# Will this change to a Trainium2 kernel pass its check?

The kernel runs 3 model parts in a row (retnet, t5enc, opt) on the 8 cores of one Trainium2 chip. It is written with Tile and Bass and kept as a source tree under src/, which a build step joins into one file. The check builds it, runs it in the instruction-level simulator with the race detector on, and compares the outputs with a reference. The source before the change passes.

## The change

~~~diff
--- a/src/common/costs.py
+++ b/src/common/costs.py
@@ -5,5 +5,5 @@
 EVACUATE = 1400
 SEND = 2600
 PER_COLUMN = 11.5
-PACE = 9000
+PACE = 4000
 
--- a/src/common/env.py
+++ b/src/common/env.py
@@ -10,9 +10,10 @@
         self.tc, self.nc, self.ins, self.outs = tc, tc.nc, ins, outs
         self.arena = Arena(tc, ctx, sbuf, banks)
         self.consts = self.vectors = self.stream = self.exchange = self.results = None
-        self.turn, self.in_partial = 0, False
+        self.turn, self.in_partial, self.t5_done = 0, False, False
         self.now = 0.0
         self.last = None
+        self.fabric = 0.0
     def tile(self, area, shape, dtype=BF, name=None):
         return self.arena.tile(area, shape, dtype, name)
     def bank(self, area, shape=(128, 512), dtype=F32, name=None):
--- a/src/common/exchange.py
+++ b/src/common/exchange.py
@@ -1,3 +1,5 @@
+from math import prod
+from src.common.costs import PER_COLUMN, SEND
 from src.common.dims import CORES, J, KT, P
 from src.common.env import BF, F32
 GROUPS = [list(range(CORES))]
@@ -9,6 +11,7 @@
 GATHER_ROWS = "R p m t -> S (R p) m t"
 class Exchange:
     def __init__(self, env, ctx):
+        self.env = env
         tile = lambda name, shape, dtype=BF: env.tile(name, shape, dtype)
         self.features = [tile(f"h_{c}", [P, KT * ROW]) for c in range(CHUNKS)]
         self.parts = [tile(f"met_{c}", [P, J, CORES, TOKENS]) for c in range(CHUNKS)]
@@ -22,6 +25,8 @@
         self.slots = dict(zip(names, self.cc.sems))
     def send(self, dst, src, slot, **pattern):
         inc = self.cc.remote_dma_broadcast_einops(dst, src, remote_sem=self.slots[slot], **pattern)
+        columns = prod(src.shape[1:]) / (CORES if "rearrange" in pattern else 1)
+        self.env.fabric = max(self.env.fabric, self.env.now + SEND / 2) + PER_COLUMN * columns
         self.cc.wait_inc(self.slots[slot], inc, acquire=[dst])
     def feature_view(self, place):
         return place.cut(self.features[place.buffer][:], KT, place.pad)
--- a/src/common/residual.py
+++ b/src/common/residual.py
@@ -2,17 +2,17 @@
 from src.common.costs import EVACUATE
 from src.common.dims import J, P
 from src.common.env import ALU, BF
-from src.common.weave import Soon, until
+from src.common.weave import Soon
 def send_gained(env, place, x, gain, j, chunk):
     out = env.tile(f"send_{place.slot}", [P, chunk.size], BF)
     env.nc.vector.tensor_scalar(out[:], x, env.vectors.column(gain, j), None, ALU.mult)
     env.exchange.gather(place, j, out[:])
 def send(env, place, x, gain, eps, chunk):
-    for j in range(J):
+    for j in range(J - 1):
         send_gained(env, place, x[:, j, :], gain, j, chunk)
-    arrival = env.now + project.arrival(chunk)
     scale = yield from send_squares(env, place, x, eps, chunk)
-    yield until(env, arrival)
+    send_gained(env, place, x[:, J - 1, :], gain, J - 1, chunk)
+    yield project.arrival(chunk)
     return scale
 def send_squares(env, place, x, eps, chunk, kind="s"):
     tiles = stats.squares(env, x, chunk)
@@ -23,10 +23,11 @@
     yield Soon(project.arrival(chunk))
     for j in range(J):
         project.add(env, after[:, j, :], before[:, j, :], project.collect(env, place, j))
-        send_gained(env, place, after[:, j, :], gain, j, chunk)
-        yield Soon(0)
-    arrival = env.now + project.arrival(chunk)
+        if j < J - 1:
+            send_gained(env, place, after[:, j, :], gain, j, chunk)
+            yield Soon(0)
     scale = yield from send_squares(env, place, after[:], eps, chunk)
-    yield until(env, arrival)
+    send_gained(env, place, after[:, J - 1, :], gain, J - 1, chunk)
+    yield project.arrival(chunk)
     return scale
 
--- a/src/common/stream.py
+++ b/src/common/stream.py
@@ -17,6 +17,7 @@
     uses: int = USES
     section: Any = None
     slow: int = 1
+    when: Any = staticmethod(lambda: True)
     def __post_init__(self):
         self.size = 2 * prod(self.source.shape[1:])
 class WeightStream:
@@ -48,13 +49,13 @@
             pass
     def pace(self):
         env = self.env
-        if env.now < self.next or not (load := self.issue()):
+        if env.now < max(self.next, env.fabric) or not (load := self.issue()):
             return
-        self.next = max(self.next, env.now - PACE) + PACE * load.slow * load.size / MIB
+        self.next = env.now + PACE * load.slow * load.size / MIB
         dep = mybir.DependencyInfo(mybir.DependencyClass.Sync, mybir.DependencyReason.DATA)
         env.tc.add_manual_dep(load.section, env.last.ins.name, dep, reason="pace of the loads")
     def hurry(self):
-        self.env.now = max(self.env.now, self.next)
+        self.env.now = max(self.env.now, self.next, self.env.fabric)
         before = self.next
         self.pace()
         return self.next != before
@@ -67,7 +68,7 @@
                 self.asides.remove(entry)
                 load.tile = place()
                 return self.begin(load)
-        if not self.waiting or (at := self.find(self.waiting[0])) is None:
+        if not self.waiting or not self.waiting[0].when() or (at := self.find(self.waiting[0])) is None:
             return None
         load = self.waiting.pop(0)
         load.at = at
--- a/src/common/vectors.py
+++ b/src/common/vectors.py
@@ -3,11 +3,11 @@
 class Vectors:
     def __init__(self, env, groups):
         self.env, self.at, self.tiles, self.bf16, self.rows, self.groups = env, {}, [], [], [], groups
-    def load(self):
+    def load(self, queue):
         raw, n, g = self.env.tile("vector_rows", [P, P], BF), 0, len(self.rows)
         for names, view in self.groups[g]:
             count = view.shape[0] // len(names)
-            self.env.nc.scalar.dma_start(out=raw[n : n + view.shape[0], :], in_=view)
+            queue.dma_start(out=raw[n : n + view.shape[0], :], in_=view)
             for name in names:
                 self.at[name] = g, n
                 n += count
--- a/src/layout.py
+++ b/src/layout.py
@@ -61,6 +61,7 @@
 for _areas in (_parts, _early, *(areas for areas, _ in _layers)):
     SBUF |= _areas
 LOWS = [_layers[0][1], max(_layers[0][1], _layers[1][1]), _layers[1][1]]
+LOW_LATE = _layers[2][1]
 BANKS = {
     "lin": (0, 1, 2),
     "wide": (2, 1, 4),
@@ -71,9 +72,14 @@
     "turned": (6, 1, 1),
     "small": (7, 1, 1),
 }
-def add_loads(stream, ins):
-    for loads, low in zip((retnet.loads(ins), t5enc.loads(ins), opt.loads(ins)), LOWS):
+def add_loads(stream, ins, t5_done):
+    for loads, low in zip((retnet.loads(ins), t5enc.loads(ins)), LOWS):
         stream.add(loads, low)
+    loads = opt.loads(ins)
+    stream.add(loads[: opt.EARLY], LOWS[-1])
+    for load in loads[opt.EARLY :]:
+        load.when = t5_done
+    stream.add(loads[opt.EARLY :], LOW_LATE)
 def vectors(ins):
     return [retnet.vectors(ins) + t5enc.vectors(ins), *opt.vectors(ins)]
 
--- a/src/main.py
+++ b/src/main.py
@@ -35,7 +35,7 @@
         env.consts = Consts(env)
         env.consts.epsilons(env, layout.EPSILONS)
         env.stream = WeightStream(env, env.arena.pool, layout.LIMIT)
-        layout.add_loads(env.stream, ins)
+        layout.add_loads(env.stream, ins, lambda: env.t5_done)
         env.vectors = Vectors(env, layout.vectors(ins))
         env.exchange, env.results = Exchange(env, ctx), Results(env)
         schedule.run(env)
--- a/src/opt/layer.py
+++ b/src/opt/layer.py
@@ -2,7 +2,7 @@
 from src.common.dims import J, P
 from src.common.env import BF, F32
 from src.common.exchange import Place
-from src.common.weave import Soon, until
+from src.common.weave import Soon
 from src.opt import attention, config, mlp, norm, qkv
 from src.opt.mask import Mask
 class Layers:
@@ -18,10 +18,12 @@
             self.folded[key].put(h, c.size)
         centred = env.tile(f"opt_centred_{c.index}", [P, J, c.size], F32)
         for j in range(J):
-            stream.send_centred(j, f"opt{i}.g_{which}", centred)
-        arrival = env.now + project.arrival(c)
+            stream.centre(j, centred)
+            if j < J - 1:
+                stream.send(j, f"opt{i}.g_{which}", centred)
         scale = yield from residual.send_squares(env, stream.place, centred[:], config.EPS, c, "v")
-        yield until(env, arrival)
+        stream.send(J - 1, f"opt{i}.g_{which}", centred)
+        yield project.arrival(c)
         return h, scale
     def attend(self, i, h, scale, stream, c):
         env, folded = self.env, self.folded[i, "a"]
--- a/src/opt/norm.py
+++ b/src/opt/norm.py
@@ -31,10 +31,10 @@
         v = self.env.nc.vector
         sums = total(self.env, self.sums, self.chunk)
         v.scalar_tensor_tensor(self.mean[:], sums, 1.0 / D, self.mean[:], ALU.mult, ALU.add)
-    def send_centred(self, j, gain, centred):
-        env, v = self.env, self.env.nc.vector
-        v.tensor_tensor(centred[:, j, :], self.x[:, j, :], self.mean[:], ALU.subtract)
-        send_gained(env, self.place, centred[:, j, :], gain, j, self.chunk)
+    def centre(self, j, centred):
+        self.env.nc.vector.tensor_tensor(centred[:, j, :], self.x[:, j, :], self.mean[:], ALU.subtract)
+    def send(self, j, gain, centred):
+        send_gained(self.env, self.place, centred[:, j, :], gain, j, self.chunk)
 class Folded:
     def __init__(self, env, norm_bias, tiles):
         self.env, self.columns = env, env.tile("opt_folded", [P, tiles], F32)
--- a/src/opt/plan.py
+++ b/src/opt/plan.py
@@ -23,6 +23,7 @@
     ("opt_mask32", 512, 1),
 ]
 UP_PIECES = [256] * 4
+EARLY = 4
 def loads(ins):
     out = []
     for i in range(config.LAYERS):
--- a/src/retnet/layer.py
+++ b/src/retnet/layer.py
@@ -8,21 +8,19 @@
     def __init__(self, env):
         self.env = env
         self.rows = {config.CHUNKS[0]: inputs.load_blocks(env, config.CHUNKS[0])}
-        env.vectors.load()
+        env.vectors.load(env.nc.scalar)
         self.angle_rows = tables.load_angles(env)
         env.stream.start()
         env.vectors.turn()
         self.angles, self.fade, self.core = None, None, None
         self.keys, self.values, self.mixed = [], [], set()
     def prepare(self):
-        env = self.env
-        self.angles = tables.angles(env, self.angle_rows)
-        self.core = env.nc.gpsimd.partition_id()
-        self.fade = tables.fade(env)
-        env.consts.more(env)
+        self.core = self.env.nc.gpsimd.partition_id()
+        self.fade = tables.fade(self.env)
+        self.env.consts.more(self.env)
     def more_vectors(self):
         for _ in self.env.vectors.groups[1:]:
-            self.env.vectors.load()
+            self.env.vectors.load(self.env.nc.gpsimd)
         yield 20_000
         for _ in self.env.vectors.groups[1:]:
             self.env.vectors.turn()
@@ -33,10 +31,11 @@
         yield lambda: len(self.keys) == c.index
         rows = self.rows.get(c) or inputs.load_blocks(env, c)
         scale = yield from inputs.turn(env, h, c, rows)
+        self.angles = self.angles or tables.angles(env, self.angle_rows)
+        cos, sin = tables.scaled_angles(env, self.angles[c], stats.along_rows(env, scale, c), c)
+        q, k, val, gate = yield from qkvg.run(env, h, scale, cos, sin, c)
         if self.fade is None:
             self.prepare()
-        cos, sin = tables.scaled_angles(env, self.angles[c], stats.along_rows(env, scale, c), c)
-        q, k, val, gate = yield from qkvg.run(env, h, scale, cos, sin, c)
         self.keys.append(k)
         self.values.append(val)
         res = inputs.own_features(env, c, self.core)
--- a/src/retnet/plan.py
+++ b/src/retnet/plan.py
@@ -15,11 +15,12 @@
         (f"ret_cols_{c}", 32, 4),
     ]
 AREAS = [
-    Shared([*_line(0, 3), *_line(1, 6)], [("trig_rows", 1536, 2), ("fade_gap", 3072, 1)]),
+    *_line(0, 3),
+    Shared(_line(1, 6), [("trig_rows", 1536, 2)]),
     ("ret_fade", 3072, 1),
     Shared([("ret_gated", 1024, 2)], [("ret_own", 512, 3)]),
     ("ret_bn", 32, 4),
-    Shared([("ret_turn", 1536, 4)], [("x_junk", 4096, 1)]),
+    Shared([("ret_turn", 1536, 4)], [("x_junk", 4096, 1)], [("fade_gap", 3072, 1)]),
 ]
 EARLY = [("x_rows", 4096, 3)]
 def loads(ins):
--- a/src/t5enc/layer.py
+++ b/src/t5enc/layer.py
@@ -8,7 +8,7 @@
 class Layer:
     def __init__(self, env, may_load):
         self.env, self.bias, self.keys, self.values = env, Bias(env, may_load), [], []
-        self.attended = set()
+        self.attended, self.left = set(), len(config.CHUNKS)
     def line(self, c, before, hand_over):
         env, place = self.env, Place(c, c.index, c.index)
         h = env.exchange.feature_view(place)
@@ -23,6 +23,8 @@
         res = env.tile(f"res_{c.index}", [P, J, c.size], F32)
         scale = yield from residual.add_and_send(env, place, before, res, "t5.g_m", config.EPS, c)
         yield from mlp.run(env, h, scale, place, c)
+        self.left -= 1
+        env.t5_done = self.left == 0
         yield Soon(project.arrival(c))
         out = env.tile(f"out_{c.index}", [P, J, c.size], BF)
         for j in range(J):
~~~

## Review

The change moves the late optimiser loads to LOW_LATE and shares fade_gap with ret_turn. How does src/layout.py place the areas, the limits and the three low marks of the weight stream?

~~~text
$ cat -n src/layout.py | sed -n '1,80p'
1	from src.common.arena import stack
2	from src.opt import plan as opt
3	from src.opt.config import EPS as OPT_EPS
4	from src.retnet import plan as retnet
5	from src.t5enc import plan as t5enc
6	from src.t5enc.config import EPS as T5_EPS
7	LIMIT = 212_800
8	EPSILONS = (T5_EPS, OPT_EPS)
9	_COMMON = [
10	    ("zeros", 1024, 1),
11	    ("ones", 256, 1),
12	    ("ones32", 512, 1),
13	    ("ident", 256, 1),
14	    ("ident32", 512, 1),
15	    ("flip", 256, 1),
16	    ("flip32", 512, 1),
17	    ("vector_rows", 256, 2),
18	    ("vectors_0", 96, 1),
19	    ("vectors_1", 256, 1),
20	    ("vectors_2", 256, 1),
21	    ("exact_0", 64, 1),
22	    ("exact_1", 128, 1),
23	    ("exact_2", 128, 1),
24	    ("eps", 32, 2),
25	    ("dev_rows_0", 768, 1),
26	    ("dev_rows_2", 768, 1),
27	    ("stat_rows_0", 1536, 1),
28	    ("stat_rows_1", 1536, 1),
29	    ("stat_rows_2", 1536, 1),
30	    ("stat_row", 1536, 2),
31	    ("square_0", 1536, 1),
32	    ("square_1", 1536, 1),
33	    ("root", 64, 6),
34	    ("column_0", 32, 1),
35	    ("column_1", 32, 1),
36	    ("top", 32, 16),
37	    ("diag", 512, 2),
38	    ("scale_0", 1536, 1),
39	    ("scale_1", 1536, 1),
40	    ("send_0", 768, 2),
41	    ("send_1", 768, 2),
42	    ("send_2", 384, 2),
43	    ("rows_out_0", 512, 3),
44	    ("rows_out_1", 512, 3),
45	    ("out_0", 1536, 1),
46	    ("out_1", 1536, 1),
47	    ("res_0", 3072, 1),
48	    ("res_1", 3072, 1),
49	    ("h_0", 12416, 1),
50	    ("h_1", 12416, 1),
51	    ("met_0", 12288, 1),
52	    ("met_1", 12288, 1),
53	]
54	_PARTS = [("part_0", 6144, 1), ("part_1", 6144, 1)]
55	SBUF, _at = stack(0, *_COMMON)
56	_parts, _end = stack(_at, *_PARTS)
57	_early, _early_end = stack(_at, *retnet.EARLY)
58	assert _early_end <= _end
59	_layers = [stack(_end, *areas) for areas in (retnet.AREAS, t5enc.AREAS, opt.AREAS)]
60	assert _layers[2][1] <= stack(_end, *t5enc.BEFORE_OPT)[1]
61	for _areas in (_parts, _early, *(areas for areas, _ in _layers)):
62	    SBUF |= _areas
63	LOWS = [_layers[0][1], max(_layers[0][1], _layers[1][1]), _layers[1][1]]
64	BANKS = {
65	    "lin": (0, 1, 2),
66	    "wide": (2, 1, 4),
67	    "ret_scores": (2, 1, 2),
68	    "ret_mix": (4, 1, 2),
69	    "t5_scores": (2, 2, 2),
70	    "opt_scores": (2, 1, 4),
71	    "turned": (6, 1, 1),
72	    "small": (7, 1, 1),
73	}
74	def add_loads(stream, ins):
75	    for loads, low in zip((retnet.loads(ins), t5enc.loads(ins), opt.loads(ins)), LOWS):
76	        stream.add(loads, low)
77	def vectors(ins):
78	    return [retnet.vectors(ins) + t5enc.vectors(ins), *opt.vectors(ins)]
~~~

The change adds a condition named when to the loads and alters pace and hurry. How does src/common/stream.py find a place and issue a load?

~~~text
$ cat -n src/common/stream.py | sed -n '1,80p'
1	from dataclasses import dataclass
2	from math import prod
3	from typing import Any
4	from concourse import mybir
5	from src.common.costs import PACE
6	from src.common.env import BF
7	USES = 2
8	MIB = 8192
9	SEMAPHORES = 8
10	@dataclass
11	class Load:
12	    name: str
13	    source: Any
14	    tile: Any = None
15	    at: int = 0
16	    size: int = 0
17	    uses: int = USES
18	    section: Any = None
19	    slow: int = 1
20	    def __post_init__(self):
21	        self.size = 2 * prod(self.source.shape[1:])
22	class WeightStream:
23	    def __init__(self, env, pool, high):
24	        self.env, self.pool, self.high = env, pool, high
25	        self.low, self.lows = high, {}
26	        self.waiting, self.live, self.loads, self.asides = [], [], {}, []
27	        self.next = 0.0
28	        self.done_sems = [env.tc.alloc_semaphore(f"load_{i}") for i in range(SEMAPHORES)]
29	        self.begun = 0
30	    def add(self, loads, low):
31	        for load in loads:
32	            assert load.name not in self.loads, load.name
33	            self.loads[load.name] = load
34	            self.lows[load.name] = low
35	            self.waiting.append(load)
36	    def find(self, load):
37	        low, size = self.lows[load.name], load.size
38	        if not self.live:
39	            return low
40	        head, tail = self.live[0].at, self.live[-1].at + self.live[-1].size
41	        if tail > head:
42	            if tail + size <= self.high:
43	                return tail
44	            return low if low + size <= head else None
45	        return tail if tail + size <= head else None
46	    def start(self):
47	        while self.issue():
48	            pass
49	    def pace(self):
50	        env = self.env
51	        if env.now < self.next or not (load := self.issue()):
52	            return
53	        self.next = max(self.next, env.now - PACE) + PACE * load.slow * load.size / MIB
54	        dep = mybir.DependencyInfo(mybir.DependencyClass.Sync, mybir.DependencyReason.DATA)
55	        env.tc.add_manual_dep(load.section, env.last.ins.name, dep, reason="pace of the loads")
56	    def hurry(self):
57	        self.env.now = max(self.env.now, self.next)
58	        before = self.next
59	        self.pace()
60	        return self.next != before
61	    def aside(self, load, place, when):
62	        self.asides.append((load, place, when))
63	    def issue(self):
64	        for entry in self.asides:
65	            load, place, when = entry
66	            if when():
67	                self.asides.remove(entry)
68	                load.tile = place()
69	                return self.begin(load)
70	        if not self.waiting or (at := self.find(self.waiting[0])) is None:
71	            return None
72	        load = self.waiting.pop(0)
73	        load.at = at
74	        self.live.append(load)
75	        load.tile = self.pool.tile(list(load.source.shape), BF, name=load.name.replace(".", "_"), offset=at)
76	        return self.begin(load)
77	    def begin(self, load):
78	        env, done = self.env, self.done_sems[self.begun % len(self.done_sems)]
79	        self.begun += 1
80	        with env.tc.tile_critical(name="load", done={(done, 16): [load.tile]}) as load.section:
~~~

Those lines gave the placement (LOWS at line 63) and the stream's ring search (find at lines 36 to 45). Hazards: LOW_LATE weights over live T5 areas; fade_gap over ret_turn; the delayed last gather losing its cross-core order; loads that never issue. The change delays the last send of a norm until after the squares. How does the current order of the squares and the J gathers stand in src/common/residual.py?

~~~text
$ cat -n src/common/residual.py | sed -n '1,31p'
1	from src.common import project, stats
2	from src.common.costs import EVACUATE
3	from src.common.dims import J, P
4	from src.common.env import ALU, BF
5	from src.common.weave import Soon, until
6	def send_gained(env, place, x, gain, j, chunk):
7	    out = env.tile(f"send_{place.slot}", [P, chunk.size], BF)
8	    env.nc.vector.tensor_scalar(out[:], x, env.vectors.column(gain, j), None, ALU.mult)
9	    env.exchange.gather(place, j, out[:])
10	def send(env, place, x, gain, eps, chunk):
11	    for j in range(J):
12	        send_gained(env, place, x[:, j, :], gain, j, chunk)
13	    arrival = env.now + project.arrival(chunk)
14	    scale = yield from send_squares(env, place, x, eps, chunk)
15	    yield until(env, arrival)
16	    return scale
17	def send_squares(env, place, x, eps, chunk, kind="s"):
18	    tiles = stats.squares(env, x, chunk)
19	    yield Soon(EVACUATE)
20	    row = stats.sum_rows(env, tiles, chunk)
21	    return stats.Scale(env, env.exchange.gather_rows(place, row[:], kind), eps, chunk)
22	def add_and_send(env, place, before, after, gain, eps, chunk):
23	    yield Soon(project.arrival(chunk))
24	    for j in range(J):
25	        project.add(env, after[:, j, :], before[:, j, :], project.collect(env, place, j))
26	        send_gained(env, place, after[:, j, :], gain, j, chunk)
27	        yield Soon(0)
28	    arrival = env.now + project.arrival(chunk)
29	    scale = yield from send_squares(env, place, after[:], eps, chunk)
30	    yield until(env, arrival)
31	    return scale
~~~

The collect before the gathers matters. What do collect, add and arrival in src/common/project.py read and wait for?

~~~text
$ cat -n src/common/project.py | sed -n '1,38p'
1	from src.common.costs import EVACUATE, PER_COLUMN, SEND
2	from src.common.dims import CORES, J, P
3	from src.common.env import ALU, BF
4	from src.common.evac import copy
5	from src.common.linear import accumulate, tiles_by_feature
6	from src.common.weights import Rows
7	def partial(env, name, moving, per, place, chunk, sums=None):
8	    weight, n = Rows(env.stream, name, len(moving), per), chunk.size
9	    yield from env.stream.wait(weight.names)
10	    if env.in_partial:
11	        yield lambda: not env.in_partial
12	    env.in_partial, parts = True, []
13	    for j in range(J):
14	        out = env.tile(f"part_{j}", [P, CORES, n], BF)
15	        yield from tiles_by_feature(
16	            env, "wide", weight, moving, range(j, J * CORES, J), n,
17	            lambda m, bank: copy(env, out[:, m // J, :], bank),
18	        )
19	        env.exchange.swap(place, j, out[:])
20	        parts.append(out)
21	    env.stream.done(*weight.names)
22	    if sums:
23	        yield EVACUATE
24	        sums(parts)
25	    env.in_partial = False
26	def arrival(chunk):
27	    return EVACUATE + SEND + PER_COLUMN * chunk.size
28	def collect(env, place, j):
29	    parts = env.exchange.part_view(place, j)
30	    bank = env.bank("wide")
31	    out = bank[:, 0 : place.n]
32	    accumulate(env, out, [(env.consts.ident[:], parts[:, r, :]) for r in range(CORES)])
33	    return out
34	def add(env, out, before, total, bias=None):
35	    if bias is None:
36	        env.nc.vector.tensor_tensor(out, total, before, ALU.add)
37	    else:
38	        env.nc.vector.scalar_tensor_tensor(out, total, bias, before, ALU.add, ALU.add)
~~~

The low mark of the late loads is the end of the optimiser areas. Which loads stand before and after index EARLY, and which areas does src/opt/plan.py declare?

~~~text
$ cat -n src/opt/plan.py | sed -n '1,39p'
1	from src.common.weights import by_columns, by_rows, rows
2	from src.opt import config
3	def _line(c):
4	    return [
5	        (f"opt_q_{c}", 768, 1),
6	        (f"opt_k_{c}", 768, 2),
7	        (f"opt_val_{c}", 1024, 2),
8	        (f"opt_mixT_{c}", 768, 1),
9	        (f"opt_hid_{c}", 3072, 1),
10	        (f"opt_mean_{c}", 768, 1),
11	        (f"opt_centred_{c}", 1536, 1),
12	        (f"opt_out_{c}", 768, 1),
13	        (f"opt_res_{c}", 1536, 1),
14	    ]
15	AREAS = [
16	    *_line(0),
17	    *_line(1),
18	    ("opt_exp", 768, 5),
19	    ("opt_turned", 3072, 1),
20	    ("opt_pre", 768, 3),
21	    ("opt_folded", 32, 3),
22	    ("opt_mask", 256, 1),
23	    ("opt_mask32", 512, 1),
24	]
25	UP_PIECES = [256] * 4
26	def loads(ins):
27	    out = []
28	    for i in range(config.LAYERS):
29	        w = {k.removeprefix("opt_w_"): v[i] for k, v in ins.items() if k.startswith("opt_w_")}
30	        for name in ("q", "k", "v"):
31	            out += by_columns(f"opt{i}.{name}", w[name], [256])
32	        out += by_rows(f"opt{i}.o", w["o"], 2)
33	        out += by_columns(f"opt{i}.up", w["up"], UP_PIECES)
34	        out += by_rows(f"opt{i}.down", w["down"], 2)
35	    return out
36	def vectors(ins):
37	    layers = range(config.LAYERS)
38	    group = lambda *names: [([f"opt{i}.{n}" for i in layers], rows(ins[f"opt_{n}"], "l (k p) -> (l k) p")) for n in names]
39	    return group("g_a", "b_q", "b_k", "b_v", "b_o", "g_m", "b_up", "b_down"), group("b_a", "b_m")
~~~

The flag t5_done is set before the last part of the T5 line. Which areas does src/t5enc/plan.py declare, and which of them reach past the end of the optimiser areas?

~~~text
$ cat -n src/t5enc/plan.py | sed -n '1,18p'
1	from src.common.weights import by_columns, by_rows, rows
2	def _line(c):
3	    return [(f"t5_q_{c}", 1536, 1), (f"t5_k_{c}", 1536, 1), (f"t5_val_{c}", 1536, 1), (f"t5_mixT_{c}", 1536, 1)]
4	BEFORE_OPT = [("t5_bias", 2816, 4), *_line(0), *_line(1), ("t5_exp", 1536, 3), ("t5_turned", 9216, 1)]
5	AREAS = [*BEFORE_OPT, ("t5_hid_0", 3840, 1), ("t5_hid_1", 3840, 1), ("t5_pre", 1536, 4)]
6	GATE_PIECES = [256, 256, 128]
7	def loads(ins):
8	    w = {k.removeprefix("t5enc_w_"): v for k, v in ins.items() if k.startswith("t5enc_w_")}
9	    out = []
10	    for name in ("q", "k", "v"):
11	        out += by_columns(f"t5.{name}", w[name], [256])
12	    out += by_rows("t5.o", w["o"], 2)
13	    gate, up = by_columns("t5.gate", w["gate"], GATE_PIECES), by_columns("t5.up", w["up"], GATE_PIECES)
14	    for pair in zip(gate, up):
15	        out += pair
16	    return out + by_rows("t5.down", w["down"], 2)
17	def vectors(ins):
18	    return [(["t5.g_a"], rows(ins["t5enc_g_a"])), (["t5.g_m"], rows(ins["t5enc_g_m"]))]
~~~

The change moves fade_gap from one shared area to another. How does src/retnet/plan.py place trig_rows, fade_gap, ret_turn and x_junk?

~~~text
$ cat -n src/retnet/plan.py | sed -n '1,37p'
1	from src.common.arena import Shared
2	from src.common.weights import by_columns, by_rows, rows
3	def _line(c, blocks):
4	    return [
5	        Shared(
6	            [(f"ret_angles_{c}", 768, 2), (f"ret_cos_{c}", 1536, 1), (f"ret_sin_{c}", 1536, 1)],
7	            [(f"ret_faded_{c}", blocks * 768, 1)],
8	            [(f"ret_mixT_{c}", 3072, 1)],
9	        ),
10	        (f"ret_q_{c}", 1536, 1),
11	        (f"ret_k_{c}", 1536, 1),
12	        (f"ret_val_{c}", 3072, 1),
13	        (f"ret_gate_{c}", 3072, 1),
14	        Shared([(f"ret_mix_{c}", 2048, 3)], [(f"ret_hid_{c}", 3072, 1)]),
15	        (f"ret_cols_{c}", 32, 4),
16	    ]
17	AREAS = [
18	    Shared([*_line(0, 3), *_line(1, 6)], [("trig_rows", 1536, 2), ("fade_gap", 3072, 1)]),
19	    ("ret_fade", 3072, 1),
20	    Shared([("ret_gated", 1024, 2)], [("ret_own", 512, 3)]),
21	    ("ret_bn", 32, 4),
22	    Shared([("ret_turn", 1536, 4)], [("x_junk", 4096, 1)]),
23	]
24	EARLY = [("x_rows", 4096, 3)]
25	def loads(ins):
26	    w = {k.removeprefix("retnet_w_"): v for k, v in ins.items() if k.startswith("retnet_w_")}
27	    return (
28	        by_columns("ret.q", w["q"], [256])
29	        + by_columns("ret.k", w["k"], [256])
30	        + by_rows("ret.v", w["v"], 8)
31	        + by_rows("ret.g", w["g"], 8)
32	        + by_rows("ret.o", w["o"], 2)
33	        + by_rows("ret.up", w["up"], 8)
34	        + by_rows("ret.down", w["down"], 2)
35	    )
36	def vectors(ins):
37	    return [(["ret.g_a"], rows(ins["retnet_g_a"])), (["ret.g_m"], rows(ins["retnet_g_m"]))]
~~~

The change takes angles out of prepare, still behind the turn, and moves the fade behind qkvg. In which order does src/retnet/layer.py run these for each chunk?

~~~text
$ cat -n src/retnet/layer.py | sed -n '1,54p'
1	from src.common import output, project, residual, stats
2	from src.common.dims import J, P
3	from src.common.env import BF
4	from src.common.exchange import Place
5	from src.common.weave import Soon
6	from src.retnet import config, inputs, mlp, qkvg, retention, tables
7	class Layer:
8	    def __init__(self, env):
9	        self.env = env
10	        self.rows = {config.CHUNKS[0]: inputs.load_blocks(env, config.CHUNKS[0])}
11	        env.vectors.load()
12	        self.angle_rows = tables.load_angles(env)
13	        env.stream.start()
14	        env.vectors.turn()
15	        self.angles, self.fade, self.core = None, None, None
16	        self.keys, self.values, self.mixed = [], [], set()
17	    def prepare(self):
18	        env = self.env
19	        self.angles = tables.angles(env, self.angle_rows)
20	        self.core = env.nc.gpsimd.partition_id()
21	        self.fade = tables.fade(env)
22	        env.consts.more(env)
23	    def more_vectors(self):
24	        for _ in self.env.vectors.groups[1:]:
25	            self.env.vectors.load()
26	        yield 20_000
27	        for _ in self.env.vectors.groups[1:]:
28	            self.env.vectors.turn()
29	            yield 0
30	    def line(self, c, hand_over):
31	        env, place = self.env, Place(c, c.index, c.index)
32	        h = env.exchange.feature_view(place)
33	        yield lambda: len(self.keys) == c.index
34	        rows = self.rows.get(c) or inputs.load_blocks(env, c)
35	        scale = yield from inputs.turn(env, h, c, rows)
36	        if self.fade is None:
37	            self.prepare()
38	        cos, sin = tables.scaled_angles(env, self.angles[c], stats.along_rows(env, scale, c), c)
39	        q, k, val, gate = yield from qkvg.run(env, h, scale, cos, sin, c)
40	        self.keys.append(k)
41	        self.values.append(val)
42	        res = inputs.own_features(env, c, self.core)
43	        mix = yield from retention.run(env, q, self.keys, self.values, gate, self.fade, c)
44	        self.mixed.add(c)
45	        yield from project.partial(env, "ret.o", [mix[:, e, :] for e in range(config.KV_TILES)], 2, place, c)
46	        scale = yield from residual.add_and_send(env, place, res, res, "ret.g_m", config.EPS, c)
47	        yield from mlp.run(env, h, scale, place, c)
48	        yield Soon(project.arrival(c))
49	        out = env.tile(f"out_{c.index}", [P, J, c.size], BF)
50	        for j in range(J):
51	            project.add(env, out[:, j, :], res[:, j, :], project.collect(env, place, j))
52	        hand_over(out)
53	        yield 40_000
54	        yield from output.deliver(env, out, c, 0, 20_000)
~~~

The fade now runs right after qkvg. Which tiles does src/retnet/qkvg.py hold in ret_turn, and does it use any result of prepare?

~~~text
$ cat -n src/retnet/qkvg.py | sed -n '1,39p'
1	from src.common.dims import KT, P
2	from src.common.env import ACT, ALU, BF, F32
3	from src.common.linear import accumulate, tiles_by_token
4	from src.common.weights import Rows
5	from src.retnet import config
6	def turned(env, name, area, h, cos, sin, chunk):
7	    nc, n = env.nc, chunk.size
8	    yield from env.stream.wait([name])
9	    weight = env.stream.get(name)
10	    banks = []
11	    for first in (0, 1):
12	        banks.append(env.bank("wide"))
13	        pairs = [(weight[:, k, first : config.DK : 2], h[:, k, :]) for k in range(KT)]
14	        accumulate(env, banks[-1][:, 0:n], pairs)
15	    even, odd = banks
16	    out = env.tile(f"{area}_{chunk.index}", [P, 2, n], BF)
17	    for i, (a, b, op) in enumerate(((even, odd, ALU.subtract), (odd, even, ALU.add))):
18	        left, right = env.tile("ret_turn", [P, n], F32), env.tile("ret_turn", [P, n], F32)
19	        nc.vector.tensor_tensor(left[:], a[:, 0:n], cos[:], ALU.mult)
20	        nc.vector.tensor_tensor(right[:], b[:, 0:n], sin[:], ALU.mult)
21	        nc.vector.tensor_tensor(out[:, i, :], left[:], right[:], op)
22	    env.stream.done(name)
23	    yield 0
24	    return out
25	def by_token(env, name, area, h, scale, func, chunk):
26	    weight = Rows(env.stream, name, KT, 8)
27	    out = env.tile(f"{area}_{chunk.index}", [P, len(chunk.blocks), config.DV], BF)
28	    def evacuate(i, block, bank):
29	        env.nc.scalar.activation(out[:, i, :], bank, func, scale=scale[:, i : i + 1])
30	    tokens = lambda block: [h[:, k, block.here] for k in range(KT)]
31	    yield from tiles_by_token(env, "lin", tokens, weight, config.DV, chunk.blocks, evacuate)
32	    env.stream.done(*weight.names)
33	    return out
34	def run(env, h, scale, cos, sin, chunk):
35	    q = yield from turned(env, "ret.q.0", "ret_q", h, cos, sin, chunk)
36	    k = yield from turned(env, "ret.k.0", "ret_k", h, cos, sin, chunk)
37	    val = yield from by_token(env, "ret.v", "ret_val", h, scale, ACT.Copy, chunk)
38	    gate = yield from by_token(env, "ret.g", "ret_gate", h, scale, ACT.Silu, chunk)
39	    return q, k, val, gate
~~~

qkvg uses neither fade nor core. The T5 flag is set after mlp.run. In src/t5enc/layer.py, which T5 tiles are allocated or read after that line?

~~~text
$ cat -n src/t5enc/layer.py | sed -n '1,32p'
1	from src.common import output, project, residual
2	from src.common.dims import J, P
3	from src.common.env import BF, F32
4	from src.common.exchange import Place
5	from src.common.weave import Soon
6	from src.t5enc import attention, config, mlp, qkv
7	from src.t5enc.bias import Bias
8	class Layer:
9	    def __init__(self, env, may_load):
10	        self.env, self.bias, self.keys, self.values = env, Bias(env, may_load), [], []
11	        self.attended = set()
12	    def line(self, c, before, hand_over):
13	        env, place = self.env, Place(c, c.index, c.index)
14	        h = env.exchange.feature_view(place)
15	        scale = yield from residual.send(env, place, before, "t5.g_a", config.EPS, c)
16	        q, k, val = yield from qkv.run(env, h, scale, c)
17	        self.keys.append(k)
18	        self.values.append(val)
19	        yield lambda: len(self.keys) == len(config.CHUNKS) and len(self.attended) == c.index and self.bias.ready()
20	        mix = yield from attention.run(env, self.bias, q, self.keys, self.values, c)
21	        self.attended.add(c)
22	        yield from project.partial(env, "t5.o", [mix[:, i, :] for i in range(mix.shape[1])], 2, place, c)
23	        res = env.tile(f"res_{c.index}", [P, J, c.size], F32)
24	        scale = yield from residual.add_and_send(env, place, before, res, "t5.g_m", config.EPS, c)
25	        yield from mlp.run(env, h, scale, place, c)
26	        yield Soon(project.arrival(c))
27	        out = env.tile(f"out_{c.index}", [P, J, c.size], BF)
28	        for j in range(J):
29	            project.add(env, out[:, j, :], res[:, j, :], project.collect(env, place, j))
30	        hand_over(out)
31	        yield 40_000
32	        yield from output.deliver(env, out, c, 1, 20_000)
~~~

When does src/t5enc/mlp.py read its piece weights, and what does it run before the T5 flag is set?

~~~text
$ cat -n src/t5enc/mlp.py | sed -n '1,27p'
1	from src.common.costs import EVACUATE
2	from src.common.dims import KT, P
3	from src.common.env import ACT, ALU, BF, F32
4	from src.common.linear import accumulate
5	from src.common.project import partial
6	from src.common.weights import Columns
7	from src.t5enc import config, plan
8	def run(env, h, scale, place, chunk):
9	    nc, n = env.nc, chunk.size
10	    gate, up = (Columns(env.stream, f"t5.{w}", plan.GATE_PIECES) for w in ("gate", "up"))
11	    moving = [h[:, k, :] for k in range(KT)]
12	    hidden = env.tile(f"t5_hid_{chunk.index}", [P, config.HIDDEN_TILES, n], BF)
13	    for m in range(config.HIDDEN_TILES):
14	        banks = []
15	        for weight in (gate, up):
16	            yield from env.stream.wait(weight.pieces(m))
17	            bank = env.bank("lin")
18	            accumulate(env, bank[:, 0:n], list(zip(weight.columns(m), moving)))
19	            pre = env.tile("t5_pre", [P, n], F32)
20	            nc.vector.tensor_tensor(pre[:], bank[:, 0:n], scale.line(), ALU.mult)
21	            banks.append(pre)
22	        nc.scalar.activation(banks[0][:], banks[0][:], ACT.Gelu_apprx_tanh)
23	        nc.vector.tensor_tensor(hidden[:, m, :], banks[0][:], banks[1][:], ALU.mult)
24	        yield 0
25	    env.stream.done(*gate.names, *up.names)
26	    yield 2 * EVACUATE
27	    yield from partial(env, "t5.down", [hidden[:, m, :] for m in range(config.HIDDEN_TILES)], 2, place, chunk)
~~~

LOW_LATE enlarges the ring: nine 8192-byte loads likely fit against SEMAPHORES 8 (stream.py 9, 78). What do docs say on reusing a done semaphore?

~~~text
$ grep -rnE 'done=|done sem|same semaphore|semaphore.*(again|reuse|earlier|before|in flight)' docs
(library or docs, not printed)
~~~

The docs named two DMAs in flight on one semaphore as a danger, a self-wait on semaphores that Tile assigns, and done values that count from a section's entry. The search did not settle whether sections on one semaphore wait for each other, so that hazard stays open. Collective internals and src/common/env.py were not opened. Does the changed kernel pass the check?

## Verdict

1. The change moves each norm's last gather behind its squares, fade_gap onto ret_turn, the later vector loads to gpsimd, and late optimiser loads to LOW_LATE, with faster pacing.
2. Gathers: before and now, the swaps collected from the cores (residual.py 24 to 26) precede the last gather. The row gather already depended on all of after, so its position keeps that order.
3. Memory: fade_gap takes 3072 bytes of ret_turn's 4 x 1536, after qkvg's reads; chunk 1 starts once keys is appended, later than prepare. qkvg uses neither fade nor core.
4. LOW_LATE lies over T5 tiles, but t5_done comes after both mlp.run calls, including their down partials. Later T5 lines use out and res, in the common area. EARLY loads keep the T5 end. T5 waits on none of the held loads.
5. Open, and weighing most: the larger ring likely holds nine loads on eight done semaphores (stream.py 9, 78). Tile likely orders sections that share one, because done values count from entry. Likely passes.

Forecast: passes.

## The check

~~~text
tile_stack_retnet_t5enc_opt.py: 48 modules, 1675 lines
Relative error of output 0 in the simulator: 4.509e-03
Relative error of output 1 in the simulator: 6.098e-03
Relative error of output 2 in the simulator: 7.608e-03
1 passed
~~~

## What the pass rests on

The changed kernel passes, as answered. The pass does not show which guard carries it, and it leaves the eight done semaphores open. The largest new freedom is weights placed from LOW_LATE, inside bytes of t5_turned, t5_hid_0 and t5_hid_1. Does the kernel still pass if these loads no longer wait for t5_done?

load.when = t5_done in src/layout.py holds back the optimiser loads after EARLY until both T5 chunks have left mlp.run. Their low mark is the end of the optimiser areas, below the end of the T5 areas, so a wrapped load can lie over t5_hid_0 or t5_hid_1. Without the condition such a load is likely placed while the T5 down projection still has to read the hidden tile. The weight then waits for reads that are traced after it, behind optimiser work that needs the weight, and Tile's scheduler should find a deadlock.

~~~diff
--- a/src/layout.py
+++ b/src/layout.py
@@ -78,7 +78,7 @@
     loads = opt.loads(ins)
     stream.add(loads[: opt.EARLY], LOWS[-1])
     for load in loads[opt.EARLY :]:
-        load.when = t5_done
+        load.when = lambda: True
     stream.add(loads[opt.EARLY :], LOW_LATE)
 def vectors(ins):
     return [retnet.vectors(ins) + t5enc.vectors(ins), *opt.vectors(ins)]
~~~

The build likely stops in Tile's scheduler with a deadlock on a tile slot, with a late optimiser weight and a T5 tile such as t5_hid_1 in the message. If no late load wraps before T5 ends, it passes.

~~~text
tile_stack_retnet_t5enc_opt.py: 48 modules, 1675 lines
Relative error of output 0 in the simulator: 4.509e-03
Relative error of output 1 in the simulator: 6.098e-03
Relative error of output 2 in the simulator: 7.608e-03
1 passed
~~~

The kernel still passed without t5_done, so in this schedule that condition is not what keeps it safe; likely no late load wraps before T5's last hidden reads. The other half of the choice is the low mark itself. Does the kernel still pass if the late weights may lie over the optimiser's own tiles?

LOW_LATE = _layers[2][1] in src/layout.py is the end of the optimiser areas, so the late weights lie above opt_q_0, opt_res_0, opt_mask and the other optimiser tiles. With the mark at _end, where these areas begin, a wrapped weight is placed over tiles that are allocated anew while the weight is unread. Tile then has to order the weight's load after reads that depend on that weight, and the scheduler should report a deadlock, or a read should find another tensor's bytes.

~~~diff
--- a/src/layout.py
+++ b/src/layout.py
@@ -61,7 +61,7 @@
 for _areas in (_parts, _early, *(areas for areas, _ in _layers)):
     SBUF |= _areas
 LOWS = [_layers[0][1], max(_layers[0][1], _layers[1][1]), _layers[1][1]]
-LOW_LATE = _layers[2][1]
+LOW_LATE = _end
 BANKS = {
     "lin": (0, 1, 2),
     "wide": (2, 1, 4),
~~~

The build likely stops in Tile's scheduler with a deadlock on tile slots or releases, naming an optimiser weight and an optimiser tile that share bytes. The 8 cores should never run.

~~~text
tile_stack_retnet_t5enc_opt.py: 48 modules, 1675 lines
E   concourse.bass_interp.DeadlockException: Deadlock detected!
E   Tile opt0_up_0_7360 (needed by I-16740, InstRemoteWaitInc from src/common/stream.py:81) is waiting for a slot of tag 'offset=100000 bytes=8192 bufs=1 align_bytes=32' of pool 'arena' (bufs=1); live tiles on the bytes of that tag's free slots: opt_q_0_7333.
E   Tile lin_7457 (needed by I-7458, InstMatmult from src/common/env.py:27) is waiting for a slot of tag 'offset=0 bytes=2048 bufs=1 align_bytes=32' of pool 'banks' (bufs=1); all of that tag's slots are held by lin_7407.
E   If the tiles on a line above must be live at the same time, raise bufs= for their tag or give some of them another tag.
E   If tiles on the same bytes must be live at the same time, give one of them other bytes, for example with offset= or a larger ring window.
Core 0 deadlocked waiting for tile slot opt0_up_0_7360 (space=SB, bytes=1048576, tag=Some("offset=100000 bytes=8192 bufs=1 align_bytes=32_arena_95")) in I-16740
Core 0 deadlocked waiting for tile slot lin_7457 (space=PSUM, bytes=262144, tag=Some("offset=0 bytes=2048 bufs=1 align_bytes=32_banks_98")) in I-7458
(cores stuck: [0]; every core's waits and its program are in check.log)
1 failed
~~~

## Why

In src/layout.py the changed kernel bases the late optimiser weights at LOW_LATE = _layers[2][1], the end of the optimiser areas. With the mark at _end, Tile's scheduler stopped the build: opt0_up_0 waited for a slot at offset 100000 while opt_q_0 was live on those bytes. That bears out this one choice; the runs do not isolate the moved gathers, fade_gap, the vector queue or the load semaphores.

The verdict was right. The first try slipped in expecting a late load over T5's unread hidden tiles: without t5_done the kernel passed, and the run does not show whether any load was placed that early.

In these runs, late weights based above the optimiser's tiles held, and late weights based at those tiles' first byte deadlocked; the source before the change also kept its optimiser weights above them.

Read before the verdict: src/layout.py:1-80, src/common/stream.py:1-80, src/common/residual.py:1-31, src/common/project.py:1-38, src/opt/plan.py:1-39, src/t5enc/plan.py:1-18, src/retnet/plan.py:1-37, src/retnet/layer.py:1-54, src/retnet/qkvg.py:1-39, src/t5enc/layer.py:1-32, src/t5enc/mlp.py:1-27.
